# Will this change to a Trainium2 kernel pass its check?

The kernel runs 3 model parts in a row (beit, dsv2, gptneo) on the 8 cores of one Trainium2 chip. It is written with Tile and Bass and kept as a source tree under src/, which a build step joins into one file. The check builds it, runs it in the instruction-level simulator with the race detector on, and compares the outputs with a reference. The source before the change passes.

## The change

~~~diff
--- a/src/beit/attention.py
+++ b/src/beit/attention.py
@@ -6,23 +6,25 @@
 def run(env, t):
     nc, sb = env.nc, env.sb
     here, start, pT = slice(t * 128, (t + 1) * 128), 384 - 128 * t, sb[f"beit.pT{t % 2}"]
-    turned = env.ps.take(TURN, (HEADS, TT, 128), BF)
+    lanes = [slice(h * DH, (h + 1) * DH) for h in range(HEADS)]
+    ps, inverse = [sb[f"beit.p{(2 * t + h) % 4}"] for h in range(HEADS)], []
     for h in range(HEADS):
-        lanes = slice(h * DH, (h + 1) * DH)
         s = env.ps.take(WIDE, (T,))
         accumulate(nc, s[:], [
             (env.k["flip"], sb["beit.bias"][:, h, start : start + T]),
-            (sb["beit.qT"][lanes, here], sb["beit.kT"][lanes, :]),
+            (sb["beit.qT"][lanes[h], here], sb["beit.kT"][lanes[h], :]),
         ])
-        p = sb[f"beit.p{(2 * t + h) % 4}"]
-        softmax.rows(env, p[:], s[:])
+        inverse.append(softmax.weights(env, ps[h][:], s[:]))
+    yield
+    turned = env.ps.take(TURN, (HEADS, TT, 128), BF)
+    for h in range(HEADS):
         for r in range(TT):
-            nc.tensor.transpose(turned[:, h, r, :], p[:, r * 128 : (r + 1) * 128], env.k["eye"])
+            nc.tensor.transpose(turned[:, h, r, :], ps[h][:, r * 128 : (r + 1) * 128], env.k["eye"])
         nc.scalar.copy(pT[:, h], turned[:, h])
+    yield
     mix = env.ps.take(SMALL, (128,))
     for h in range(HEADS):
-        lanes = slice(h * DH, (h + 1) * DH)
-        accumulate(nc, mix[lanes, :], [(sb["beit.v"][:, r, lanes], pT[:, h, r, :]) for r in range(TT)])
-    nc.vector.tensor_scalar(sb["beit.mixT"][:, t, :], mix[:], env.vec("beit.b_v"), None, ALU.add)
-    env.ex.swap(sb["beit.mix_all"][:, t], sb["beit.mixT"][:, t, :], "R p (S c) -> S p R c")
+        accumulate(nc, mix[:, lanes[h]], [(pT[:, h, r, :], sb["beit.v"][:, r, lanes[h]]) for r in range(TT)])
+        nc.vector.tensor_scalar(sb["beit.mix"][:, t, lanes[h]], mix[:, lanes[h]], inverse[h], None, ALU.mult)
+    env.ex.swap(sb["beit.mix_all"][:, t], sb["beit.mix"][:, t], "R (S t) c -> S (R t) c")
 
--- a/src/beit/config.py
+++ b/src/beit/config.py
@@ -9,13 +9,13 @@
 ORDER = (1, 2, 3, 0)
 SPEC = {
     "beit_w_q": (None, WAY8), "beit_w_k": (None, WAY8), "beit_w_v": (None, WAY8),
-    "beit_b_q": (WAY8,), "beit_b_k": (WAY8,), "beit_b_v": (WAY8,), "beit_pos_bias": (WAY8, None),
+    "beit_b_q": (WAY8,), "beit_b_k": (WAY8,), "beit_pos_bias": (WAY8, None),
     "beit_w_up": (None, WAY8), "beit_b_up": (WAY8,), "beit_w_down": (WAY8, None),
 }
 VECTORS = [
     *((n, f"beit_{n}", KT) for n in ("g_a", "b_a")),
-    *((n, f"beit_{n}", 1) for n in ("b_q", "b_k", "b_v")),
-    *((n, f"beit_{n}", KT) for n in ("b_o", "ls_a", "g_m", "b_m", "b_down", "ls_m")),
+    *((n, f"beit_{n}", 1) for n in ("b_q", "b_k")),
+    *((n, f"beit_{n}", KT) for n in ("b_v", "b_o", "ls_a", "g_m", "b_m", "b_down", "ls_m")),
     ("b_up", "beit_b_up", MT),
 ]
 
--- a/src/beit/ffn.py
+++ b/src/beit/ffn.py
@@ -2,6 +2,10 @@
 from src.common.banks import WIDE
 from src.common.matmul import accumulate
 from src.common.types import ACT
+def run(env, t):
+    up(env, t)
+    yield
+    down(env, t)
 def up(env, t):
     nc, sb, hid = env.nc, env.sb, env.sb[f"beit.hid{t % 2}"]
     acts = sb["beit.h2T_all"][:, t]
--- a/src/beit/finish.py
+++ b/src/beit/finish.py
@@ -8,6 +8,7 @@
     y = env.small.tile([128, KT, SHARE], F32, name="y")
     nc.vector.tensor_tensor(y[:], ps[:], env.vec.spread("beit.ls_m", SHARE), ALU.mult)
     nc.vector.tensor_tensor(sb["beit.yT"][:, t], y[:], sb["beit.base_m"][:, t], ALU.add)
+    yield
 def output(env):
     nc, sb = env.nc, env.sb
     flat, rows = sb["beit.y_flat"], sb["beit.y_rows"]
--- a/src/beit/plan.py
+++ b/src/beit/plan.py
@@ -17,7 +17,7 @@
     Buf("beit.bias", (HEADS, SPAN), BF, "start", "beit.attention"),
     *(Buf(f"beit.p{i}", (T,), BF, "beit.attention", "beit.attention") for i in range(4)),
     *(Buf(f"beit.pT{i}", (HEADS, TT, 128), BF, "beit.attention", "beit.attention") for i in range(2)),
-    Buf("beit.mixT", (TT, 128), BF, "beit.attention", "beit.attention"),
+    Buf("beit.mix", (TT, 128), BF, "beit.attention", "beit.attention"),
     Buf("beit.w_o", (8, D), BF, "start", "beit.ffn"),
     Buf("beit.x2T", (TT, KT, SHARE), F32, "beit.attention", "beit.ffn"),
     Buf("beit.base_m", (TT, KT, SHARE), F32, "beit.attention", "beit.ffn"),
@@ -29,7 +29,7 @@
     Buf("beit.yT", (TT, KT, SHARE), BF, "beit.ffn", "beit.output"),
     Buf("beit.y_flat", (KT, OWN), BF, "beit.output", "beit.output"),
     Buf("beit.y_rows", (D,), BF, "beit.output", "beit.output", OWN),
-    Buf("beit.mix_all", (TT, 8, SHARE), BF, "beit.qkv", "beit.ffn"),
+    Buf("beit.mix_all", (TT, 128), BF, "beit.qkv", "beit.ffn"),
     Buf("beit.h2T_all", (TT, 8, KT, SHARE), BF, "beit.qkv", "beit.ffn"),
     Buf("beit.parts", (TT, D), BF, "beit.qkv", "beit.ffn"),
 ]
--- a/src/beit/project.py
+++ b/src/beit/project.py
@@ -2,21 +2,27 @@
 from src.common import norms
 from src.common.banks import SMALL
 from src.common.matmul import accumulate
-from src.common.types import ALU, BF, SHARE
+from src.common.types import ALU, BF, F32, SHARE
 def run(env, t):
     nc, sb = env.nc, env.sb
     x2, own = sb["beit.x2T"][:, t], slice(t * SHARE, (t + 1) * SHARE)
     spread = lambda name: env.vec.spread(f"beit.{name}", SHARE)
+    turned = env.ps.take(SMALL, (8, SHARE), BF)
+    nc.tensor.transpose(turned[:], sb["beit.mix_all"][:, t], env.k["eye"])
+    mix = env.small.tile([128, 8, SHARE], BF, name="mixT")
+    nc.vector.tensor_tensor(mix[:], turned[:], spread("b_v"), ALU.add)
+    yield
     ps = env.ps.take(SMALL, (KT, SHARE))
     for m in range(KT):
-        accumulate(nc, ps[:, m, :], [(sb["beit.w_o"][:, r, m * 128 : (m + 1) * 128], sb["beit.mix_all"][:, t, r, :]) for r in range(8)])
+        accumulate(nc, ps[:, m, :], [(sb["beit.w_o"][:, r, m * 128 : (m + 1) * 128], mix[:, r, :]) for r in range(8)])
     nc.vector.tensor_tensor(x2, ps[:], spread("ls_a"), ALU.mult)
     nc.vector.tensor_tensor(x2, x2, sb["beit.base_a"][:, :, own], ALU.add)
     rounded = env.small.tile([128, KT, SHARE], BF, name="rounded")
     nc.scalar.copy(rounded[:], x2)
-    norms.columns_layer_norm(env, sb["beit.h2T"][:, t], x2, rounded[:], D, EPS, spread("g_m"), spread("b_m"))
+    yield
+    yield from norms.columns_layer_norm(env, sb["beit.h2T"][:, t], x2, rounded[:], D, EPS, spread("g_m"), spread("b_m"))
     env.ex.gather(sb["beit.h2T_all"][:, t], sb["beit.h2T"][:, t], "R p j t -> S p R j t")
-    base = sb["beit.base_m"][:, t]
-    nc.gpsimd.tensor_tensor(base, spread("b_down"), spread("ls_m"), ALU.mult)
-    nc.gpsimd.tensor_tensor(base, base, x2, ALU.add)
+    both = env.small.tile([128, KT], F32, name="bias_scale")
+    nc.vector.tensor_tensor(both[:], env.vec("beit.b_down"), env.vec("beit.ls_m"), ALU.mult)
+    nc.vector.tensor_tensor(sb["beit.base_m"][:, t], x2, both[:].unsqueeze(2).to_broadcast([128, KT, SHARE]), ALU.add)
 
--- a/src/common/norms.py
+++ b/src/common/norms.py
@@ -21,23 +21,23 @@
     _, blocks, n = x.shape
     ps = env.ps.take(SMALL, (n,))
     accumulate(env.nc, ps[:], [(env.k["ones"], x[:, j, :]) for j in range(blocks)])
-    return ps
+    return ps[:]
 def squares(env, x):
     sq = env.small.tile([128, *x.shape[1:]], BF, name="squares")
     env.nc.scalar.activation(sq[:], x, ACT.Square)
     return sq[:]
 def load_tables(env):
     env.nc.scalar.preload_act_table_set("natural_log_exp_and_others")
-def columns_rms(env, x, count, eps):
-    return rsqrt(env, column_sums(env, squares(env, x))[:], x.shape[2:], 1.0 / count, eps)
 def columns_layer_norm(env, out, x, bf, count, eps, gain, bias):
     nc, (_, blocks, n) = env.nc, x.shape
     over = lambda t: t[:].unsqueeze(1).to_broadcast([128, blocks, n])
     mean = env.small.tile([128, n], F32, name="mean")
-    nc.vector.tensor_scalar(mean[:], column_sums(env, bf)[:], 1.0 / count, None, ALU.mult)
+    nc.vector.tensor_scalar(mean[:], column_sums(env, bf), 1.0 / count, None, ALU.mult)
     c = env.small.tile([128, blocks, n], F32, name="centered")
     nc.vector.tensor_tensor(c[:], x, over(mean), ALU.subtract)
-    rstd = columns_rms(env, c[:], count, eps)
+    sq = squares(env, c[:])
+    yield
+    rstd = rsqrt(env, column_sums(env, sq), (n,), 1.0 / count, eps)
     nc.vector.tensor_tensor(c[:], c[:], over(rstd), ALU.mult)
     nc.vector.tensor_tensor(c[:], c[:], gain, ALU.mult)
     nc.vector.tensor_tensor(out, c[:], bias, ALU.add)
--- /dev/null
+++ b/src/common/order.py
@@ -0,0 +1,19 @@
+def run(*threads):
+    for thread in threads:
+        for _ in thread:
+            pass
+def pipeline(threads, lag=1):
+    active, threads, step = [], list(threads), 0
+    while active or threads:
+        if threads and step % lag == 0:
+            active.insert(0, threads.pop(0))
+        active = [t for t in active if next(t, active) is not active]
+        step += 1
+def weave(*threads):
+    active = list(threads)
+    while active:
+        active = [t for t in active if next(t, active) is not active]
+def chain(*threads):
+    for thread in threads:
+        yield from thread
+
--- a/src/common/softmax.py
+++ b/src/common/softmax.py
@@ -1,5 +1,5 @@
 from src.common.types import ACT, ALU, AX, F32
-def rows(env, out, s, scale=1.0):
+def weights(env, out, s, scale=1.0):
     nc, n = env.nc, s.shape[0]
     top = env.small.tile([128, 1], F32, name="top")
     nc.vector.tensor_reduce(top[:n], s, axis=AX.X, op=ALU.max, negate=True)
@@ -11,5 +11,8 @@
     nc.scalar.activation(out, s, ACT.Exp, bias=top[:n], scale=scale, accum_out=total[:n])
     inverse = env.small.tile([128, 1], F32, name="inverse")
     nc.vector.reciprocal(inverse[:n], total[:n])
-    nc.vector.tensor_scalar(out, out, inverse[:n], None, ALU.mult)
+    return inverse[:n]
+def rows(env, out, s, scale=1.0):
+    inverse = weights(env, out, s, scale)
+    env.nc.vector.tensor_scalar(out, out, inverse, None, ALU.mult)
 
--- a/src/dsv2/attention.py
+++ b/src/dsv2/attention.py
@@ -6,18 +6,21 @@
 def run(env, a):
     nc, sb, pT = env.nc, env.sb, env.sb[f"dsv2.pT{a % 2}"]
     here, n = slice(a * 128, (a + 1) * 128), (a + 1) * 128
-    turned = env.ps.take(TURN, (HEADS, TT, 128), BF)
+    ps = [sb[f"dsv2.p{2 * (a % 2) + h}"] for h in range(HEADS)]
     for h in range(HEADS):
         lanes = slice(h * ROPE, (h + 1) * ROPE)
         s = env.ps.take(WIDE, (T,))
         nc.tensor.matmul(s[:, :n], lhsT=sb["dsv2.qT"][:, h, here], rhs=sb["dsv2.kT"][:, h, :n], start=True, stop=False)
         nc.tensor.matmul(s[:, :n], lhsT=sb["dsv2.q_rotT"][lanes, here], rhs=sb["dsv2.k_rotT"][lanes, :n], start=False, stop=False)
         nc.tensor.matmul(s[:, here], lhsT=env.k["eye"], rhs=env.k["mask"], start=False, stop=True)
-        p = sb[f"dsv2.p{h}"]
-        softmax.rows(env, p[:, :n], s[:, :n], SCALE)
+        softmax.rows(env, ps[h][:, :n], s[:, :n], SCALE)
+    yield
+    turned = env.ps.take(TURN, (HEADS, TT, 128), BF)
+    for h in range(HEADS):
         for r in range(a + 1):
-            nc.tensor.transpose(turned[:, h, r, :], p[:, r * 128 : (r + 1) * 128], env.k["eye"])
+            nc.tensor.transpose(turned[:, h, r, :], ps[h][:, r * 128 : (r + 1) * 128], env.k["eye"])
         env.evac.copy(pT[:, h, : a + 1], turned[:, h, : a + 1])
+    yield
     mix = env.ps.take(SMALL, (HEADS, 128))
     for h in range(HEADS):
         accumulate(nc, mix[:, h, :], [(sb["dsv2.v"][:, r, h * 128 : (h + 1) * 128], pT[:, h, r, :]) for r in range(a + 1)])
--- a/src/dsv2/experts.py
+++ b/src/dsv2/experts.py
@@ -17,6 +17,7 @@
             weight = sb["dsv2.gate" if cols.stop <= EXPERT else "dsv2.gate_mixed"]
             nc.vector.tensor_tensor(silu[:n], silu[:n], weight[:n, here], ALU.mult)
         nc.vector.tensor_tensor(sb[f"dsv2.hid{a % 2}"][:n, m, :], ps[:n, 1, :], silu[:n], ALU.mult)
+        yield
 def down(env, a):
     nc, sb = env.nc, env.sb
     part, hid, w = sb[f"dsv2.part{a % 2}"], sb[f"dsv2.hid{a % 2}"], sb["dsv2.w_down"]
@@ -24,6 +25,7 @@
         ps = env.ps.take(WIDE, (512,))
         accumulate(nc, ps[:], [(hid[:n, m, :], w[:n, m, c : c + 512]) for m, n in enumerate(SIZES)])
         env.evac.copy(part[:, c : c + 512], ps[:])
+        yield
     if a == TT - 1:
         env.ex.gather(sb["neo.x_parts"][:], part[128 - SHARE :, :], "R t n -> S (R t) n")
     env.ex.swap(sb["dsv2.parts"][:, a], part[:], "R (S t) n -> S (R t) n")
--- a/src/dsv2/finish.py
+++ b/src/dsv2/finish.py
@@ -7,6 +7,7 @@
     ps = reduce.columns(env, sb["dsv2.parts"][:, a], KT)
     nc.vector.tensor_tensor(y, ps[:], sb["dsv2.x2T"][:, a], ALU.add)
     rows = sb["dsv2.y_rows"]
+    yield
     for c in range(0, KT, 8):
         turned = env.ps.take(TURN, (1024,), BF, SHARE)
         for j in range(8):
--- a/src/dsv2/hand.py
+++ b/src/dsv2/hand.py
@@ -1,5 +1,5 @@
 from src.common import norms
-from src.common.banks import SMALL
+from src.common.banks import SMALL, TURN
 from src.common.matmul import accumulate
 from src.common.types import ALU, BF, F32, SHARE
 from src.dsv2.config import EPS, HALF, KH, KL, LORA, ROPE
@@ -14,17 +14,21 @@
     for half in (0, 1):
         gain = env.vec("dsv2.g_a")[:, half * KH : (half + 1) * KH].unsqueeze(2).to_broadcast([128, KH, SHARE])
         nc.vector.tensor_tensor(h[:, half], y, gain, ALU.mult)
-    ps = env.ps.take(SMALL, (KL + 1, SHARE))
+    squares = norms.squares(env, y)
+    yield
+    ps = env.ps.take(TURN, (KL + 1, SHARE))
     product = lambda out, cols: accumulate(nc, out, [(w[:, half, j, cols], h[:, half, j, :]) for half in (0, 1) for j in range(KH)])
     for m in range(KL):
         product(ps[:, m, :], slice(m * 128, (m + 1) * 128))
     product(ps[:ROPE, KEY, :], slice(LORA, LORA + ROPE))
     v = env.small.tile([128, 2, SHARE], F32, name="both_v")
-    nc.vector.tensor_scalar(v[:, 0], norms.column_sums(env, norms.squares(env, y))[:], 1.0 / HALF, EPS, ALU.mult, ALU.add)
+    nc.vector.tensor_scalar(v[:, 0], norms.column_sums(env, squares), 1.0 / HALF, EPS, ALU.mult, ALU.add)
+    squares = norms.squares(env, ps[:, :KL])
     key = env.small.tile([128, SHARE], BF, name="key")
     nc.vector.tensor_copy(key[:ROPE], ps[:ROPE, KEY, :])
+    yield
     mean = env.small.tile([128, SHARE], F32, name="mean_lat")
-    nc.vector.tensor_scalar(mean[:], norms.column_sums(env, norms.squares(env, ps[:, :KL]))[:], 1.0 / LORA, None, ALU.mult)
+    nc.vector.tensor_scalar(mean[:], norms.column_sums(env, squares), 1.0 / LORA, None, ALU.mult)
     nc.vector.scalar_tensor_tensor(v[:, 1], v[:, 0], EPS, mean[:], ALU.mult, ALU.add)
     r = norms.rsqrt(env, v[:], (2, SHARE))
     lat = env.small.tile([128, KL, SHARE], F32, name="lat")
--- a/src/dsv2/lift.py
+++ b/src/dsv2/lift.py
@@ -3,11 +3,12 @@
 from src.dsv2.config import DV, HEADS, KL
 from src.dsv2.hand import KEY
 def run(env, a):
-    nc, sb, flat = env.nc, env.sb, env.sb["dsv2.lat_flat"]
+    nc, sb, flat = env.nc, env.sb, env.sb[f"dsv2.lat_flat{a % 2}"]
     here, lat = slice(a * 128, (a + 1) * 128), sb["dsv2.latT"][:, a]
     w = sb["dsv2.w_lift"][:].rearrange("p j (h c) -> p j h c", h=HEADS)
     nc.vector.tensor_copy(flat[:].rearrange("p j (r t) -> p r j t", r=8), lat[:, :, :KL, :])
     nc.scalar.copy(sb["dsv2.k_rotT"][:, here].rearrange("p (r t) -> p r t", r=8), lat[:, :, KEY, :])
+    yield
     ps = env.ps.take(WIDE, (HEADS, 128))
     for h in range(HEADS):
         accumulate(nc, ps[:, h, :], [(w[:, j, h, :DV], flat[:, j, :]) for j in range(KL)])
--- a/src/dsv2/plan.py
+++ b/src/dsv2/plan.py
@@ -16,16 +16,16 @@
     *(Buf(f"dsv2.{n}_ownT", (OWN,), BF, "dsv2.fold", "beit.ffn") for n in ("cos", "sin")),
     Buf("dsv2.latT_own", (TT, BLOCKS, SHARE), BF, "beit.ffn", "dsv2.attention"),
     Buf("dsv2.qT", (HEADS, T), BF, "dsv2.attention", "dsv2.attention"),
-    Buf("dsv2.q_raw", (128,), BF, "dsv2.attention", "dsv2.attention"),
-    Buf("dsv2.q_norm", (128,), F32, "dsv2.attention", "dsv2.attention"),
-    Buf("dsv2.q_sin", (128,), F32, "dsv2.attention", "dsv2.attention"),
+    *(Buf(f"dsv2.q_raw{i}", (128,), BF, "dsv2.attention", "dsv2.attention") for i in range(2)),
+    *(Buf(f"dsv2.q_norm{i}", (128,), F32, "dsv2.attention", "dsv2.attention") for i in range(2)),
+    *(Buf(f"dsv2.q_sin{i}", (128,), F32, "dsv2.attention", "dsv2.attention") for i in range(2)),
     Buf("dsv2.q_rotT", (T,), BF, "dsv2.attention", "dsv2.attention"),
     Buf("dsv2.w_lift", (KL, LIFTW), BF, "start", "dsv2.attention"),
-    Buf("dsv2.lat_flat", (KL, 128), BF, "dsv2.attention", "dsv2.attention"),
+    *(Buf(f"dsv2.lat_flat{i}", (KL, 128), BF, "dsv2.attention", "dsv2.attention") for i in range(2)),
     Buf("dsv2.kT", (HEADS, T), BF, "dsv2.attention", "dsv2.attention"),
     Buf("dsv2.k_rotT", (T,), BF, "dsv2.attention", "dsv2.attention"),
     Buf("dsv2.v", (TT, 256), BF, "dsv2.attention", "dsv2.attention"),
-    *(Buf(f"dsv2.p{i}", (T,), BF, "dsv2.attention", "dsv2.attention") for i in range(2)),
+    *(Buf(f"dsv2.p{i}", (T,), BF, "dsv2.attention", "dsv2.attention") for i in range(4)),
     *(Buf(f"dsv2.pT{i}", (HEADS, TT, 128), BF, "dsv2.attention", "dsv2.attention") for i in range(2)),
     Buf("dsv2.mixT", (TT, HEADS, 128), BF, "dsv2.attention", "dsv2.attention"),
     Buf("dsv2.w_o", (2, D), BF, "start", "dsv2.attention"),
--- a/src/dsv2/project.py
+++ b/src/dsv2/project.py
@@ -4,6 +4,7 @@
 from src.common.types import ALU, BF, F32, SHARE
 from src.dsv2.config import D, EPS, HEADS, KH, KT, TT
 def run(env, a):
+    yield
     nc, sb, part = env.nc, env.sb, env.sb[f"dsv2.part{a % 2}"]
     for c in range(0, D, 512):
         ps = env.ps.take(WIDE, (512,))
@@ -17,7 +18,9 @@
     halves = lambda ap: ap.rearrange("p (h j) t -> p h j t", h=2)
     y = sb["beit.yT"][:, a + 1].unsqueeze(1).to_broadcast([128, 2, KH, SHARE])
     nc.vector.tensor_tensor(halves(x2), halves(ps[:]), y, ALU.add)
-    r = norms.columns_rms(env, x2, D, EPS)
+    squares = norms.squares(env, x2)
+    yield
+    r = norms.rsqrt(env, norms.column_sums(env, squares), (SHARE,), 1.0 / D, EPS)
     nc.vector.tensor_tensor(h[:], x2, r[:].unsqueeze(1).to_broadcast([128, KT, SHARE]), ALU.mult)
     nc.vector.tensor_tensor(sb["dsv2.h2T"][:, a], h[:], env.vec.spread("dsv2.g_m", SHARE), ALU.mult)
     env.ex.gather(sb["dsv2.h2T_all"][:, a], sb["dsv2.h2T"][:, a], "R p j t -> S p R j t")
--- a/src/dsv2/query.py
+++ b/src/dsv2/query.py
@@ -5,17 +5,18 @@
 from src.dsv2.hand import NORM
 def run(env, a):
     nc, sb, w = env.nc, env.sb, env.sb["dsv2.wf_q"]
-    here, acts, raw, norm = slice(a * 128, (a + 1) * 128), sb["dsv2.hT"][:, a], sb["dsv2.q_raw"], sb["dsv2.q_norm"]
+    here, acts, raw, norm = slice(a * 128, (a + 1) * 128), sb["dsv2.hT"][:, a], sb[f"dsv2.q_raw{a % 2}"], sb[f"dsv2.q_norm{a % 2}"]
     ps = env.ps.take(WIDE, (HEADS + 1, 128))
     for m in (HEADS, 0, 1):
         accumulate(nc, ps[:, m, :], [(w[:, j, m * 128 : (m + 1) * 128], acts[:, :, j, :]) for j in range(KH)])
     parts = sb["dsv2.latT"][:, a]
     nc.vector.tensor_tensor(norm[:].rearrange("p (r t) -> p r t", r=8), parts[:, :, NORM, :], parts[:, :, NORM + 1, :], ALU.add)
     nc.vector.tensor_tensor(raw[:], ps[:, HEADS, :], norm[:], ALU.mult)
+    yield
     turned = env.ps.take(SMALL, (128,))
     nc.tensor.matmul(turned[:], lhsT=env.k["turn"], rhs=raw[:], start=True, stop=True)
     nc.vector.tensor_tensor(sb["dsv2.qT"][:, :, here], ps[:, :HEADS, :], norm[:].unsqueeze(1).to_broadcast([128, HEADS, 128]), ALU.mult)
     nc.vector.tensor_tensor(raw[:], raw[:], sb["dsv2.cosT"][:, here], ALU.mult)
-    nc.vector.tensor_tensor(sb["dsv2.q_sin"][:], turned[:], sb["dsv2.sinT"][:, here], ALU.mult)
-    nc.vector.tensor_tensor(sb["dsv2.q_rotT"][:, here], sb["dsv2.q_sin"][:], raw[:], ALU.add)
+    nc.vector.tensor_tensor(sb[f"dsv2.q_sin{a % 2}"][:], turned[:], sb["dsv2.sinT"][:, here], ALU.mult)
+    nc.vector.tensor_tensor(sb["dsv2.q_rotT"][:, here], sb[f"dsv2.q_sin{a % 2}"][:], raw[:], ALU.add)
 
--- a/src/gptneo/attention.py
+++ b/src/gptneo/attention.py
@@ -11,17 +11,20 @@
         nc.tensor.matmul(sT[:, i : i + 1], lhsT=sb["neo.kT"][:, h, b, :], rhs=q[:, i : i + 1], start=True, stop=True)
     nc.vector.tensor_tensor(sb["neo.qk"][:], q[:], kv[:, 0, :], ALU.mult)
     nc.vector.tensor_copy(sb["neo.s"][:], sT[:])
+    yield
     s = env.ps.take(SMALL, (PAST + 1,), rows=PAIRS)
     nc.tensor.transpose(s[:, :PAST], sb["neo.s"][:], env.k.eye32)
     nc.tensor.matmul(s[:, PAST:], lhsT=sb["neo.qk"][:], rhs=env.k.ones32, start=True, stop=True)
     p = sb["neo.p"]
     softmax.rows(env, p[:], s[:], SCALE)
     nc.vector.tensor_scalar(sb["neo.p_new"][:], env.k["eye"][:PAIRS, :PAIRS], p[:, PAST:], None, ALU.mult)
+    yield
     pT = env.ps.take(SMALL, (2, PAIRS))
     nc.tensor.transpose(pT[:, 0, :], p[:, :PAST], env.k.eye32[:PAIRS, :PAIRS])
     nc.tensor.matmul(pT[:, 1, :], lhsT=env.k["ones"][:PAIRS, :], rhs=sb["neo.p_new"][:], start=True, stop=True)
     nc.vector.tensor_copy(sb["neo.pT"][:], pT[:, 0, :])
     nc.vector.tensor_tensor(sb["neo.new"][:], pT[:, 1, :], kv[:, 1, :], ALU.mult)
+    yield
     mix = env.ps.take(SMALL, (PAIRS,))
     for h, b, i in pairs:
         nc.tensor.matmul(mix[:, i : i + 1], lhsT=sb["neo.v_past"][:, b, h, :], rhs=sb["neo.pT"][:, i : i + 1], start=True, stop=True)
--- a/src/gptneo/finish.py
+++ b/src/gptneo/finish.py
@@ -9,9 +9,11 @@
         turned = env.ps.take(TURN, (1024,), BF, B)
         for j in range(8):
             nc.tensor.transpose(turned[:, j * 128 : (j + 1) * 128], sb["neo.xT"][:, c + j, :], env.k["eye"])
+        yield
         nc.vector.tensor_tensor(sb["neo.base"][:, cols], turned[:], sb["neo.b_o"][:, cols], ALU.add)
 def run(env):
     nc, sb = env.nc, env.sb
+    yield
     for c in range(0, D, 512):
         cols = slice(c, c + 512)
         ps = env.ps.take(WIDE, (512,), rows=B)
--- a/src/gptneo/norm.py
+++ b/src/gptneo/norm.py
@@ -6,5 +6,6 @@
     env.vec.turn("neo")
     ps = reduce.columns(env, sb["neo.x_parts"], KT)
     nc.vector.tensor_tensor(x[:], ps[:], sb["neo.res"][:, 7], ALU.add)
-    norms.columns_layer_norm(env, sb["neo.hT"][:], x[:], x[:], D, EPS, env.vec.spread("neo.g_a", B), env.vec.spread("neo.b_a", B))
+    yield
+    yield from norms.columns_layer_norm(env, sb["neo.hT"][:], x[:], x[:], D, EPS, env.vec.spread("neo.g_a", B), env.vec.spread("neo.b_a", B))
 
--- a/src/gptneo/plan.py
+++ b/src/gptneo/plan.py
@@ -9,7 +9,7 @@
     Buf("neo.kT", (HEADS, B, PAST), BF, "neo.cache", "neo.attention"),
     *(Buf(f"neo.w_{n}", (KT, HEADS * DH), BF, "dsv2.experts", "neo.attention") for n in "qkv"),
     Buf("neo.v_past", (B, HEADS, DH), BF, "dsv2.experts", "neo.attention"),
-    Buf("neo.w_o", (HEADS, D), BF, "dsv2.experts", "neo.attention"),
+    Buf("neo.w_o", (HEADS, D), BF, "neo.attention", "neo.attention"),
     Buf("neo.b_o", (D,), BF, "dsv2.experts", "end", B),
     Buf("neo.xT", (KT, B), BF, "dsv2.experts", "neo.attention"),
     Buf("neo.hT", (KT, B), BF, "dsv2.experts", "neo.attention"),
--- a/src/gptneo/project.py
+++ b/src/gptneo/project.py
@@ -6,6 +6,7 @@
     for c in range(0, D, 512):
         ps = env.ps.take(WIDE, (512,), rows=B)
         accumulate(nc, ps[:], [(sb["neo.mixT"][:, h * B : (h + 1) * B], sb["neo.w_o"][:, h, c : c + 512]) for h in range(HEADS)])
+        yield
         env.evac.copy(part[:, c : c + 512], ps[:])
     env.ex.gather(sb["neo.parts"][:], part[:], "R t n -> S (R t) n")
 
--- a/src/gptneo/qkv.py
+++ b/src/gptneo/qkv.py
@@ -8,6 +8,7 @@
         for h in range(HEADS):
             cols = slice(h * 128, (h + 1) * 128)
             accumulate(nc, ps[:, i, h * B : (h + 1) * B], [(sb[f"neo.w_{n}"][:, j, cols], sb["neo.hT"][:, j, :]) for j in range(KT)])
+        yield
     nc.vector.tensor_copy(sb["neo.q"][:], ps[:, 0, :])
     nc.scalar.copy(sb["neo.kv"][:], ps[:, 1:, :])
 
--- a/src/schedule.py
+++ b/src/schedule.py
@@ -5,8 +5,11 @@
 from src.beit import plan as beit_plan
 from src.beit import project as beit_project
 from src.beit import qkv as beit_qkv
+from src.beit.config import ORDER
 from src.common import norms
-from src.common.types import BF
+from src.common.order import chain, pipeline, weave
+from src.common.order import run as run_all
+from src.common.types import BF, ENG
 from src.dsv2 import attention as dsv2_attention
 from src.dsv2 import experts as dsv2_experts
 from src.dsv2 import finish as dsv2_finish
@@ -37,53 +40,46 @@
     env.phase("beit.qkv")
     with env.ex.open("beit", [env.sb[n] for n in (*beit_plan.LANDING, *dsv2_plan.HANDED)], 18):
         beit_qkv.run(env)
-        env.tc.no_sync_barrier()
         env.phase("beit.attention")
-        A, P, U, D, F = beit_attention.run, beit_project.run, beit_ffn.up, beit_ffn.down, beit_finish.run
-        steps = [(A, 1), (A, 2), (P, 1), (A, 3), (P, 2), (A, 0), (P, 3)]
-        for stage, t in steps:
-            stage(env, t)
-        env.tc.no_sync_barrier()
+        pipeline([beit_attention.run(env, t) for t in ORDER])
+        pipeline([beit_project.run(env, t) for t in ORDER], lag=2)
         env.phase("dsv2.fold")
         env.vec.turn("dsv2")
         dsv2_fold.tables(env)
         dsv2_fold.run(env)
         env.phase("beit.ffn")
-        H = lambda env, t: dsv2_hand.run(env, t - 1)
-        steps = [(U, 1), (D, 1), (P, 0), (U, 2), (D, 2), (U, 3), (F, 1), (H, 1), (D, 3), (U, 0), (F, 2), (H, 2), (D, 0), (F, 3), (H, 3), (F, 0)]
-        for stage, t in steps:
-            stage(env, t)
+        U = lambda t: beit_ffn.run(env, t)
+        H = lambda t: chain(beit_finish.run(env, t), dsv2_hand.run(env, t - 1))
+        run_all(U(1), U(2), U(3))
+        weave(H(1), U(0))
+        pipeline([H(2), H(3), beit_finish.run(env, 0)], lag=3)
 def second_half(env):
     env.phase("dsv2.attention")
     env.landing["beit_rows"] = env.nc.dram_tensor("beit_rows", [8, 64, 1024], BF)
     env.landing["dsv2_rows"] = env.nc.dram_tensor("dsv2_rows", [3, 8, 16, 2048], BF)
     landing = [*(env.sb[n] for n in (*dsv2_plan.LANDING, *neo_plan.LANDING)), *env.landing.values()]
     with env.ex.open("dsv2", landing, 16):
-        Q, L, A, P, N = dsv2_query.run, dsv2_lift.run, dsv2_attention.run, dsv2_project.run, dsv2_project.norm
-        steps = [(Q, 0), (L, 0), (A, 0), (P, 0), (Q, 1), (L, 1), (A, 1), (P, 1), (N, 0), (Q, 2), (L, 2), (A, 2), (P, 2), (N, 1), (N, 2)]
-        for stage, a in steps:
-            stage(env, a)
+        block = lambda a: chain(*(stage(env, a) for stage in (dsv2_query.run, dsv2_lift.run, dsv2_attention.run, dsv2_project.run)))
+        N = lambda a: dsv2_project.norm(env, a)
+        run_all(block(0))
+        weave(block(1), chain(block(2)))
+        run_all(N(0), N(1), N(2))
         env.phase("beit.output")
         beit_finish.output(env)
         env.phase("neo.cache")
         neo_cache.run(env)
         env.phase("dsv2.experts")
-        U, D, F = dsv2_experts.up, dsv2_experts.down, dsv2_finish.run
-        U(env, 0), D(env, 0), U(env, 2), D(env, 2)
-        F(env, 0)
-        U(env, 1, range(0, 4))
-        neo_norm.run(env)
-        U(env, 1, range(4, 7))
+        U = lambda a, *columns: dsv2_experts.up(env, a, *columns)
+        D, F = (lambda a: dsv2_experts.down(env, a)), (lambda a: dsv2_finish.run(env, a))
+        run_all(U(0), D(0), U(2), D(2))
+        weave(F(0), U(1, range(0, 4)))
+        run_all(neo_norm.run(env))
+        run_all(U(1, range(4, 7)))
         env.phase("neo.attention")
-        neo_qkv.run(env)
-        F(env, 2)
-        neo_attention.run(env)
-        neo_project.run(env)
-        D(env, 1)
-        neo_finish.base(env)
-        neo_finish.run(env)
-        F(env, 1)
+        run_all(neo_qkv.run(env), F(2), neo_attention.run(env), neo_project.run(env), D(1))
+        run_all(neo_finish.base(env), neo_finish.run(env), F(1))
 def run(env):
-    first_half(env)
-    second_half(env)
+    with env.tc.manual_schedule(engines={ENG.PE}):
+        first_half(env)
+        second_half(env)
 
~~~

## Review

The change reorders stages into generators, moves buffers in plan files, and puts PE under a manual schedule. This look lists the files of src/ to find where PSUM banks and exchanges are set. Which files define banks and exchanges?

~~~text
$ wc -l src/*
    1 src/NAME
   27 src/beit/attention.py
   20 src/beit/config.py
   18 src/beit/ffn.py
   22 src/beit/finish.py
   23 src/beit/norm.py
   54 src/beit/plan.py
   21 src/beit/project.py
   17 src/beit/qkv.py
  206 src/build.py
   45 src/common/arena.py
   14 src/common/banks.py
   33 src/common/consts.py
   15 src/common/env.py
   17 src/common/evac.py
   25 src/common/exchange.py
    4 src/common/matmul.py
   43 src/common/norms.py
    7 src/common/reduce.py
   14 src/common/softmax.py
   26 src/common/stream.py
   12 src/common/types.py
   34 src/common/vectors.py
   24 src/dsv2/attention.py
   16 src/dsv2/config.py
   29 src/dsv2/experts.py
   17 src/dsv2/finish.py
   30 src/dsv2/fold.py
   45 src/dsv2/hand.py
   17 src/dsv2/lift.py
   74 src/dsv2/plan.py
   27 src/dsv2/project.py
   20 src/dsv2/query.py
   28 src/gptneo/attention.py
   11 src/gptneo/cache.py
   10 src/gptneo/config.py
   20 src/gptneo/finish.py
    9 src/gptneo/norm.py
   44 src/gptneo/plan.py
   10 src/gptneo/project.py
   12 src/gptneo/qkv.py
   30 src/main.py
   88 src/schedule.py
 1259 total
~~~

The list shows banks.py and exchange.py under src/common, and main.py beside src/schedule.py; the change removes the barriers inside the beit exchange. This look reads main.py. How are pools made?

~~~text
$ cat -n src/main.py | sed -n '1,30p'
1	from contextlib import ExitStack
2	from src import schedule
3	from src.beit import config as beit_config
4	from src.beit import plan as beit_plan
5	from src.common import consts
6	from src.common.arena import Arena
7	from src.common.banks import Banks
8	from src.common.env import Env
9	from src.common.evac import Evac
10	from src.common.exchange import Exchange
11	from src.common.stream import Stream
12	from src.common.vectors import Vectors
13	from src.dsv2 import config as dsv2_config
14	from src.dsv2 import plan as dsv2_plan
15	from src.gptneo import config as neo_config
16	from src.gptneo import plan as neo_plan
17	def input_shard_spec():
18	    return {**beit_config.SPEC, **dsv2_config.SPEC, **neo_config.SPEC}
19	def tile_stack_beit_dsv2_gptneo_kernel(tc, ins, outs):
20	    bufs = [*consts.BUFS, *beit_plan.BUFS, *dsv2_plan.BUFS, *neo_plan.BUFS]
21	    with ExitStack() as stack:
22	        env = Env(tc, ins, outs)
23	        env.sb = Arena(stack.enter_context(tc.sbuf_pool(name="arena", bufs=1)), bufs, schedule.PHASES)
24	        env.small = stack.enter_context(tc.sbuf_pool(name="small", bufs=2))
25	        env.ps = Banks(stack.enter_context(tc.psum_pool(name="banks", bufs=1)))
26	        env.ex, env.evac = Exchange(tc), Evac(tc.nc)
27	        env.vec = Vectors(env, {"beit": beit_config.VECTORS, "dsv2": dsv2_config.VECTORS, "neo": neo_config.VECTORS})
28	        env.stream = Stream(env, [*beit_plan.loads(env), *dsv2_plan.loads(env), *neo_plan.loads(env)])
29	        env.k = consts.Consts(tc.nc, env.sb)
30	        schedule.run(env)
~~~

This look prints the lines of banks.py. Which PSUM pools and slots stand behind env.ps.take?

~~~text
$ grep -rnE . src/common/banks.py
1:from src.common.types import F32, P
2:BANK = 2048
3:WIDE = (0, 1, 2)
4:TURN = (3, 4)
5:SMALL = (5, 6, 7)
6:class Banks:
7:    def __init__(self, pool):
8:        self.pool, self.count, self.turn = pool, 0, {}
9:    def take(self, ring, shape, dtype=F32, rows=P):
10:        i = self.turn.get(ring, 0)
11:        self.turn[ring] = (i + 1) % len(ring)
12:        self.count += 1
13:        label = f"bank{ring[i]}_{self.count}"
14:        return self.pool.tile([rows, *shape], dtype, name=label, tag=label, offset=ring[i] * BANK)
~~~

This look reads exchange.py. Which semaphores, queues and waits do swap and gather use, and how are they counted?

~~~text
$ cat -n src/common/exchange.py | sed -n '1,25p'
1	from src.common.types import ALL
2	class Exchange:
3	    def __init__(self, tc):
4	        self.tc, self.handle, self.next = tc, None, 0
5	    def open(self, name, landing, count):
6	        return Opened(self, name, [t[:] for t in landing], count)
7	    def _send(self, dst, src, **pattern):
8	        sem = self.handle.sems[self.next]
9	        self.next += 1
10	        with self.tc.high_priority():
11	            inc = self.handle.remote_dma_broadcast_einops(dst, src, remote_sem=sem, **pattern)
12	        return self.handle.wait_inc(sem, inc, acquire=[dst])
13	    def gather(self, dst, src, pattern):
14	        return self._send(dst, src, repeat=pattern)
15	    def swap(self, dst, src, pattern):
16	        return self._send(dst, src, rearrange=pattern)
17	class Opened:
18	    def __init__(self, exchange, name, landing, count):
19	        self.exchange = exchange
20	        self.context = exchange.tc.collective(replica_groups=ALL, shared_outs=landing, sems=count, stream=name)
21	    def __enter__(self):
22	        self.exchange.handle, self.exchange.next = self.context.__enter__(), 0
23	    def __exit__(self, *error):
24	        self.exchange.handle = None
25	        return self.context.__exit__(*error)
~~~

Banks hand out a new tag per take at a fixed bank offset, pool small has two buffers per name, and exchanges take one semaphore per send; each decides hazards once generators interleave. Where do docs describe manual_schedule and what it fixes?

~~~text
$ grep -rnE 'manual_schedule|no_sync_barrier' docs
(library or docs, not printed)
~~~

The docs pointed to 02-tile.md, line 184, where a listed engine keeps the written order inside the region while Tile still adds data waits. This look reads that page. What does it say of orders that cannot be kept?

~~~text
$ cat -n docs/trainium-docs/programming-models/02-tile.md | sed -n '160,225p'
(library or docs, not printed)
~~~

For such a region, line 206 of the page says that the compile stops if the written order makes an engine wait for a pool slot whose release comes solely from work written later on that same engine. This look searches src/ for takes, small tile allocations and nc.any. Which ring does each take use, and which names have two slots each in pool small?

~~~text
$ grep -rnE 'ps\.take\(|small\.tile\(|nc\.any|engines=' src
src/gptneo/project.py:7:        ps = env.ps.take(WIDE, (512,), rows=B)
src/gptneo/finish.py:9:        turned = env.ps.take(TURN, (1024,), BF, B)
src/gptneo/finish.py:17:        ps = env.ps.take(WIDE, (512,), rows=B)
src/gptneo/attention.py:9:    sT = env.ps.take(SMALL, (PAIRS,))
src/gptneo/attention.py:14:    s = env.ps.take(SMALL, (PAST + 1,), rows=PAIRS)
src/gptneo/attention.py:20:    pT = env.ps.take(SMALL, (2, PAIRS))
src/gptneo/attention.py:25:    mix = env.ps.take(SMALL, (PAIRS,))
src/gptneo/cache.py:8:            ps = env.ps.take(TURN, (8, PAST), BF)
src/gptneo/qkv.py:6:    ps = env.ps.take(SMALL, (3, PAIRS))
src/common/reduce.py:4:    ps = env.ps.take(SMALL, (blocks, SHARE))
src/common/vectors.py:25:        ps = env.ps.take(TURN, (n,), BF)
src/common/softmax.py:4:    top = env.small.tile([128, 1], F32, name="top")
src/common/softmax.py:7:        scaled = env.small.tile([128, 1], F32, name="scaled")
src/common/softmax.py:10:    total = env.small.tile([128, 1], F32, name="sum")
src/common/softmax.py:12:    inverse = env.small.tile([128, 1], F32, name="inverse")
src/common/norms.py:6:    out = env.small.tile([128, *shape], F32, name="rsqrt")
src/common/norms.py:12:    both = env.small.tile([128, len(tiles), 2], F32, name="both")
src/common/norms.py:14:        parts = env.small.tile([128, n, 6], F32, name="parts")
src/common/norms.py:22:    ps = env.ps.take(SMALL, (n,))
src/common/norms.py:26:    sq = env.small.tile([128, *x.shape[1:]], BF, name="squares")
src/common/norms.py:36:    mean = env.small.tile([128, n], F32, name="mean")
src/common/norms.py:38:    c = env.small.tile([128, blocks, n], F32, name="centered")
src/beit/norm.py:12:        ps = env.ps.take(WIDE, (T,), BF)
src/beit/norm.py:18:    ps = env.ps.take(TURN, (KT, OWN), BF)
src/beit/norm.py:21:    both = env.small.tile([128, KT], env.vec("beit.b_o").dtype, name="bias_scale")
src/beit/project.py:10:    ps = env.ps.take(SMALL, (KT, SHARE))
src/beit/project.py:15:    rounded = env.small.tile([128, KT, SHARE], BF, name="rounded")
src/beit/finish.py:8:    y = env.small.tile([128, KT, SHARE], F32, name="y")
src/beit/finish.py:15:    ps = env.ps.take(TURN, (D,), BF, OWN)
src/beit/attention.py:9:    turned = env.ps.take(TURN, (HEADS, TT, 128), BF)
src/beit/attention.py:12:        s = env.ps.take(WIDE, (T,))
src/beit/attention.py:22:    mix = env.ps.take(SMALL, (128,))
src/beit/ffn.py:8:    ps = env.ps.take(WIDE, (MT, 128))
src/beit/ffn.py:15:        ps = env.ps.take(WIDE, (512,))
src/beit/qkv.py:8:        ps = env.ps.take(WIDE, (T,))
src/beit/qkv.py:14:    ps = env.ps.take(WIDE, (TT, 128))
src/dsv2/experts.py:11:        ps = env.ps.take(WIDE, (2, 128))
src/dsv2/experts.py:24:        ps = env.ps.take(WIDE, (512,))
src/dsv2/query.py:9:    ps = env.ps.take(WIDE, (HEADS + 1, 128))
src/dsv2/query.py:15:    turned = env.ps.take(SMALL, (128,))
(59 lines in all)
~~~

The take list shows the rings WIDE, TURN and SMALL (three, two and three banks in banks.py), no nc.any among 40 of 59 lines, and inverse in pool small with two slots, now held over two yields. This look asks where wait_inc and remote_dma_broadcast_einops are defined.

~~~text
$ grep -rnE 'def wait_inc|def remote_dma_broadcast_einops|def collective|class TileCollective|def remote_dma|class .*Collective' lib/concourse
(library or docs, not printed)
~~~

This look prints the rest of the takes and small tiles, in src/dsv2 alone. Which ring does hand, lift, attention, project and finish take from?

~~~text
$ grep -rnE 'ps\.take\(|small\.tile\(|nc\.any|yield|nc\.gpsimd' src/dsv2
src/dsv2/experts.py:11:        ps = env.ps.take(WIDE, (2, 128))
src/dsv2/experts.py:24:        ps = env.ps.take(WIDE, (512,))
src/dsv2/query.py:9:    ps = env.ps.take(WIDE, (HEADS + 1, 128))
src/dsv2/query.py:15:    turned = env.ps.take(SMALL, (128,))
src/dsv2/hand.py:13:    h = env.small.tile([128, 2, KH, SHARE], BF, name="gained")
src/dsv2/hand.py:17:    ps = env.ps.take(SMALL, (KL + 1, SHARE))
src/dsv2/hand.py:22:    v = env.small.tile([128, 2, SHARE], F32, name="both_v")
src/dsv2/hand.py:24:    key = env.small.tile([128, SHARE], BF, name="key")
src/dsv2/hand.py:26:    mean = env.small.tile([128, SHARE], F32, name="mean_lat")
src/dsv2/hand.py:30:    lat = env.small.tile([128, KL, SHARE], F32, name="lat")
src/dsv2/hand.py:39:    ps = env.ps.take(SMALL, (2, SHARE))
src/dsv2/hand.py:40:    turn = env.small.tile([128, 2, SHARE], F32, name="turn")
src/dsv2/project.py:9:        ps = env.ps.take(WIDE, (512,))
src/dsv2/project.py:15:    x2, h = sb["dsv2.x2T"][:, a], env.small.tile([128, KT, SHARE], F32, name="centered")
src/dsv2/project.py:25:        rounded = env.small.tile([128, KT, SHARE], BF, name="rounded2")
src/dsv2/fold.py:19:        ps = env.ps.take(TURN, (T,), BF)
src/dsv2/fold.py:24:        ps = env.ps.take(TURN, (OWN,), BF)
src/dsv2/lift.py:11:    ps = env.ps.take(WIDE, (HEADS, 128))
src/dsv2/lift.py:15:    ps = env.ps.take(WIDE, (HEADS * DV,))
src/dsv2/finish.py:11:        turned = env.ps.take(TURN, (1024,), BF, SHARE)
src/dsv2/attention.py:9:    turned = env.ps.take(TURN, (HEADS, TT, 128), BF)
src/dsv2/attention.py:12:        s = env.ps.take(WIDE, (T,))
src/dsv2/attention.py:21:    mix = env.ps.take(SMALL, (HEADS, 128))
~~~

This look reads dsv2 hand.py, whose changed form holds a TURN bank, tile both_v and tile key across yields. Which later lines use them?

~~~text
$ cat -n src/dsv2/hand.py | sed -n '1,45p'
1	from src.common import norms
2	from src.common.banks import SMALL
3	from src.common.matmul import accumulate
4	from src.common.types import ALU, BF, F32, SHARE
5	from src.dsv2.config import EPS, HALF, KH, KL, LORA, ROPE
6	KEY, NORM = KL, KL + 1
7	BLOCKS = KL + 3
8	def run(env, a):
9	    nc, sb, w = env.nc, env.sb, env.sb["dsv2.w_kv"]
10	    y, out = sb["beit.yT"][:, a + 1], sb["dsv2.latT_own"][:, a]
11	    over = lambda t, n: t.unsqueeze(1).to_broadcast([128, n, SHARE])
12	    env.ex.gather(sb["dsv2.hT"][:, a], y, "R p j t -> S p R j t")
13	    h = env.small.tile([128, 2, KH, SHARE], BF, name="gained")
14	    for half in (0, 1):
15	        gain = env.vec("dsv2.g_a")[:, half * KH : (half + 1) * KH].unsqueeze(2).to_broadcast([128, KH, SHARE])
16	        nc.vector.tensor_tensor(h[:, half], y, gain, ALU.mult)
17	    ps = env.ps.take(SMALL, (KL + 1, SHARE))
18	    product = lambda out, cols: accumulate(nc, out, [(w[:, half, j, cols], h[:, half, j, :]) for half in (0, 1) for j in range(KH)])
19	    for m in range(KL):
20	        product(ps[:, m, :], slice(m * 128, (m + 1) * 128))
21	    product(ps[:ROPE, KEY, :], slice(LORA, LORA + ROPE))
22	    v = env.small.tile([128, 2, SHARE], F32, name="both_v")
23	    nc.vector.tensor_scalar(v[:, 0], norms.column_sums(env, norms.squares(env, y))[:], 1.0 / HALF, EPS, ALU.mult, ALU.add)
24	    key = env.small.tile([128, SHARE], BF, name="key")
25	    nc.vector.tensor_copy(key[:ROPE], ps[:ROPE, KEY, :])
26	    mean = env.small.tile([128, SHARE], F32, name="mean_lat")
27	    nc.vector.tensor_scalar(mean[:], norms.column_sums(env, norms.squares(env, ps[:, :KL]))[:], 1.0 / LORA, None, ALU.mult)
28	    nc.vector.scalar_tensor_tensor(v[:, 1], v[:, 0], EPS, mean[:], ALU.mult, ALU.add)
29	    r = norms.rsqrt(env, v[:], (2, SHARE))
30	    lat = env.small.tile([128, KL, SHARE], F32, name="lat")
31	    nc.vector.tensor_tensor(lat[:], ps[:, :KL], over(r[:, 1], KL), ALU.mult)
32	    nc.vector.tensor_tensor(out[:, :KL], lat[:], env.vec.spread("dsv2.g_c", SHARE), ALU.mult)
33	    turn_key(env, out[:, KEY], key, r[:, 0], a)
34	    nc.vector.tensor_copy(out[:, NORM], r[:, 0])
35	    nc.vector.tensor_tensor(out[:, NORM + 1], r[:, 0], out[:, NORM], ALU.subtract)
36	    env.ex.gather(sb["dsv2.latT"][:, a], out, "R p j t -> S p R j t")
37	def turn_key(env, out, key, r, a):
38	    nc, own = env.nc, slice(a * SHARE, (a + 1) * SHARE)
39	    ps = env.ps.take(SMALL, (2, SHARE))
40	    turn = env.small.tile([128, 2, SHARE], F32, name="turn")
41	    for i, (table, angles) in enumerate((("twin", "cos"), ("twin_turn", "sin"))):
42	        nc.tensor.matmul(ps[:, i, :], lhsT=env.k[table][:ROPE], rhs=key[:ROPE], start=True, stop=True)
43	        nc.vector.tensor_tensor(turn[:, i], ps[:, i], env.sb[f"dsv2.{angles}_ownT"][:, own], ALU.mult)
44	    nc.vector.tensor_tensor(turn[:, 0], turn[:, 0], turn[:, 1], ALU.add)
45	    nc.vector.tensor_tensor(out, turn[:, 0], r, ALU.mult)
~~~

The search pointed to tile.py line 727 for wait_inc and 952 for the broadcast, without naming an engine; the take at hand.py line 17 changes from SMALL to TURN, with its bank used at lines 27 and 31. Open hazards: inverse slots, PE order blocking on banks, waits after the lost barriers. On which engine does wait_inc wait?

~~~text
$ cat -n lib/concourse/tile.py | sed -n '727,806p'
(library or docs, not printed)
~~~

On the block's own semaphores and without block_collective the wait_inc marker executes nothing itself, and later users of the acquired buffer wait. The transpose in beit project into an (8, SHARE) tile from 128 columns stays open. Slots and orders came out sound on the lines read. Does the changed kernel pass?

## Verdict

1. The change cuts stages at yields, interleaves them, removes two no_sync_barriers and fixes PE order; docs 02-tile.md line 184 keeps the data waits.
2. Inverse slots: pool small has two (main.py 24), but three attention threads overlap. B's reciprocals wait for A's multiply, hence A's mix matmuls. Written PE order is C scores, B transposes, A mix, then D. B transposes read what exp writes, not the inverse. C scores reuse WIDE banks of A1 and B0, freed by exp. D's second score needs C0's exp, hence sum slots behind A mix, already issued. No cycle.
3. Banks: hand holds a TURN bank and query a WIDE bank over one yield; their last readers, on the vector engine, come before the next writer of that bank in written order.
4. Arrivals: wait_inc on the block's own semaphores executes nothing itself without block_collective (tile.py 745); later users of dst wait, and all sends precede their readers in written order.
5. Values: apart from rounding, dividing after mixing is equivalent, since the mix is linear in a query row's weights and these share one factor; b_v was added after the mix before the change too, and is now added after the exchange.
6. Open: the transpose shape test was not seen; it likely accepts equal sizes. The slot cycle weighs most and comes out sound.

Forecast: passes.

## The check

~~~text
tile_stack_beit_dsv2_gptneo.py: 42 modules, 1149 lines
Relative error of output 0 in the simulator: 3.434e-03
Relative error of output 1 in the simulator: 5.876e-03
Relative error of output 2 in the simulator: 6.497e-03
1 passed
~~~

## What the pass rests on

The check printed 1 passed, with relative errors from 3.434e-03 to 6.497e-03. The choice weighed is the pair of lat_flat tiles, written ahead of the yield in lift. Which lines of the changed lift.py write flat, and which matmuls read it behind the yield?

~~~text
$ cat -n src/dsv2/lift.py | sed -n '1,18p'
1	from src.common.banks import WIDE
2	from src.common.matmul import accumulate
3	from src.dsv2.config import DV, HEADS, KL
4	from src.dsv2.hand import KEY
5	def run(env, a):
6	    nc, sb, flat = env.nc, env.sb, env.sb[f"dsv2.lat_flat{a % 2}"]
7	    here, lat = slice(a * 128, (a + 1) * 128), sb["dsv2.latT"][:, a]
8	    w = sb["dsv2.w_lift"][:].rearrange("p j (h c) -> p j h c", h=HEADS)
9	    nc.vector.tensor_copy(flat[:].rearrange("p j (r t) -> p r j t", r=8), lat[:, :, :KL, :])
10	    nc.scalar.copy(sb["dsv2.k_rotT"][:, here].rearrange("p (r t) -> p r t", r=8), lat[:, :, KEY, :])
11	    yield
12	    ps = env.ps.take(WIDE, (HEADS, 128))
13	    for h in range(HEADS):
14	        accumulate(nc, ps[:, h, :], [(w[:, j, h, :DV], flat[:, j, :]) for j in range(KL)])
15	    env.evac.copy(sb["dsv2.kT"][:, :, here], ps[:])
16	    ps = env.ps.take(WIDE, (HEADS * DV,))
17	    accumulate(nc, ps[:], [(flat[:, j, :], w[:, j, :, DV:]) for j in range(KL)])
18	    env.evac.copy(sb["dsv2.v"][:, a, :], ps[:])
~~~

This look prints the changed schedule's weave, chain and block lines. Do blocks 1 and 2 reach the writing of flat one after the other before either reads it?

~~~text
$ grep -rnE 'weave|chain|block\(|pipeline' src/schedule.py
10:from src.common.order import chain, pipeline, weave
44:        pipeline([beit_attention.run(env, t) for t in ORDER])
45:        pipeline([beit_project.run(env, t) for t in ORDER], lag=2)
52:        H = lambda t: chain(beit_finish.run(env, t), dsv2_hand.run(env, t - 1))
54:        weave(H(1), U(0))
55:        pipeline([H(2), H(3), beit_finish.run(env, 0)], lag=3)
62:        block = lambda a: chain(*(stage(env, a) for stage in (dsv2_query.run, dsv2_lift.run, dsv2_attention.run, dsv2_project.run)))
64:        run_all(block(0))
65:        weave(block(1), chain(block(2)))
75:        weave(F(0), U(1, range(0, 4)))
~~~

This look prints every line of src/ that names lat_flat. Is lift.py the one file that uses these tiles beside the plan?

~~~text
$ grep -rnE lat_flat src
src/dsv2/plan.py:24:    *(Buf(f"dsv2.lat_flat{i}", (KL, 128), BF, "dsv2.attention", "dsv2.attention") for i in range(2)),
src/dsv2/lift.py:6:    nc, sb, flat = env.nc, env.sb, env.sb[f"dsv2.lat_flat{a % 2}"]
~~~

This look prints the yields of dsv2 query, lift and attention. How many yields stand in query before lift begins?

~~~text
$ grep -rnE yield src/dsv2
src/dsv2/experts.py:20:        yield
src/dsv2/experts.py:28:        yield
src/dsv2/query.py:15:    yield
src/dsv2/hand.py:18:    yield
src/dsv2/hand.py:29:    yield
src/dsv2/project.py:7:    yield
src/dsv2/project.py:22:    yield
src/dsv2/lift.py:11:    yield
src/dsv2/finish.py:10:    yield
src/dsv2/attention.py:17:    yield
src/dsv2/attention.py:23:    yield
~~~

The grep shows one yield in query.py, line 15, and one in lift.py, line 11, so under weave (schedule.py line 65) both blocks write flat in their second step and read it in the third. The patch gives both blocks lat_flat0. Do the outputs leave the tolerance, or does another check stop the run?

Separate lat_flat tiles for blocks 1 and 2 keep block 1's latents across the yield at lift.py line 11. With lat_flat0 alone, block 2's copy at line 9 is written before block 1's matmuls at lines 14 and 17. Both blocks then use one tile in that written order, and likely no race arises; block 1's matmuls read block 2's latents, and kT and v of block 1 repeat block 2. The kernel should fail with wrong values.

~~~diff
--- a/src/dsv2/lift.py
+++ b/src/dsv2/lift.py
@@ -3,7 +3,7 @@
 from src.dsv2.config import DV, HEADS, KL
 from src.dsv2.hand import KEY
 def run(env, a):
-    nc, sb, flat = env.nc, env.sb, env.sb[f"dsv2.lat_flat{a % 2}"]
+    nc, sb, flat = env.nc, env.sb, env.sb["dsv2.lat_flat0"]
     here, lat = slice(a * 128, (a + 1) * 128), sb["dsv2.latT"][:, a]
     w = sb["dsv2.w_lift"][:].rearrange("p j (h c) -> p j h c", h=HEADS)
     nc.vector.tensor_copy(flat[:].rearrange("p j (r t) -> p r j t", r=8), lat[:, :, :KL, :])
~~~

Wrong values: the build and the run finish without a race or deadlock, output 0 keeps its error of 3.434e-03, and output 1 exceeds its tolerance, likely with output 2 as well.

~~~text
tile_stack_beit_dsv2_gptneo.py: 42 modules, 1149 lines
Relative error of output 0 in the simulator: 3.434e-03
Relative error of output 1 in the simulator: 1.962e-01
Relative error of output 2 in the simulator: 2.334e-01
E   AssertionError: relative error 1.961709e-01 > 2e-2 in output 1
E   assert 0.19617092364936067 < 0.02
1 failed
~~~

## Why

In src/schedule.py, weave(block(1), chain(block(2))) alternates two blocks. Each copies its latents to flat at src/dsv2/lift.py line 9, before the yield at line 11, and reads them in the matmuls at lines 14 and 17. The change picks lat_flat0 or lat_flat1 by a % 2, so block 2's copy leaves block 1's latents intact. With lat_flat0 for both, block 2's copy is written before block 1's matmuls: output 0 stayed at 3.434e-03, but output 1 rose from 5.876e-03 to 1.962e-01 and failed the 2e-2 limit. The runs do not isolate the inverse slots, the PE order or the removed barriers. In these runs, the check passed where each block's latents were read before another block's copy was written to the same tile, and failed where that copy was written first.

Read before the verdict: src/main.py:1-30, src/common/exchange.py:1-25, docs/trainium-docs/programming-models/02-tile.md:160-225, src/dsv2/hand.py:1-45, lib/concourse/tile.py:727-806.
